# Will this change to a Trainium2 kernel pass its check?

The kernel runs 4 model parts in a row (deberta, fastc, griffin, zamba) on the 8 cores of one Trainium2 chip. It is written with Tile and Bass and kept as a source tree under src/, which a build step joins into one file. The check builds it, runs it in the instruction-level simulator with the race detector on, and compares the outputs with a reference. The source before the change passes.

## The change

~~~diff
--- a/src/common/consts.py
+++ b/src/common/consts.py
@@ -5,6 +5,7 @@
         CONST,
         [
             ("ident", (128, 128), BF),
+            ("twice", (128, 128), BF),
             ("rev", (128, 104), BF),
             ("ones", (128, 128), BF),
             ("ones32", (128, 128), F32),
@@ -25,5 +26,6 @@
         nc.vector.memset(k[name][:], value).then_inc(k.dve, 1)
     nc.vector.wait_ge(k.pool, 2)
     nc.vector.tensor_copy(out=k["rev"][0:104, :], in_=k["ident"][0:104, 0:104][:, ::-1]).then_inc(k.dve, 1)
-    return 0, 0, 4, 2
+    nc.vector.tensor_scalar(out=k["twice"][:], in0=ident, scalar1=2.0, scalar2=None, op0=mybir.AluOpType.mult).then_inc(k.dve, 1)
+    return 0, 0, 5, 2
 
--- a/src/common/mlp.py
+++ b/src/common/mlp.py
@@ -12,14 +12,16 @@
         mm.then_inc(k.upped, 1)
         nc.scalar.wait_ge(k.upped, b + h + 1)
         nc.scalar.activation(out=hid[:, h, :], in_=ps, func=func, bias=bias[:, h : h + 1]).then_inc(k.acted, 1)
-def down(k, n, b, blocks, weights, hid, bank, halves, T):
+def down(k, n, b, blocks, weights, hid, begin, halves, T):
     p, a, v, g = n
     nc = k.nc
     for i, (lo, w) in enumerate(halves):
+        out = k.bank(4 + i)[0:T, 0:w]
+        begin(out, slice(lo, lo + w))
         for h in range(blocks):
             if i == 0:
                 nc.tensor.wait_ge(k.acted, b + h + 1)
-            mm = nc.tensor.matmul(k.bank(bank + i)[0:T, 0:w], lhsT=hid[:, h, :], rhs=weights(h)[:, lo : lo + w], start=h == 0, stop=h == blocks - 1)
+            mm = nc.tensor.matmul(out, lhsT=hid[:, h, :], rhs=weights(h)[:, lo : lo + w], start=False, stop=h == blocks - 1)
         mm.then_inc(k.pe, 1)
     return p + len(halves), a, v, g
 
--- a/src/common/norm.py
+++ b/src/common/norm.py
@@ -1,19 +1,21 @@
 from concourse import mybir
 ALU = mybir.AluOpType
 ACT = mybir.ActivationFunctionType
-def add_rows(k, n, x, ps, res, halves, rows):
+def begin_rows(k, out, res, row, eye):
+    T = out.shape[0]
+    k.nc.tensor.matmul(out, lhsT=eye[0:T, 0:T], rhs=res, start=True, stop=False)
+    k.nc.tensor.matmul(out, lhsT=k["ones"][0:1, 0:T], rhs=row, start=False, stop=False)
+def begin_turned(k, out, xT, row):
+    T = out.shape[0]
+    k.nc.tensor.matmul(out, lhsT=k["ones"][0:1, 0:T], rhs=row, start=True, stop=False)
+    for c in range(xT.shape[1]):
+        k.nc.tensor.matmul(out[:, c * 128 : c * 128 + 128], lhsT=xT[:, c, :], rhs=k["ident"][:], start=False, stop=False)
+def stats(k, n, parts, first):
     p, a, v, g = n
-    nc, s = k.nc, k["stat"]
-    for i, (lo, w) in enumerate(halves):
-        nc.vector.wait_ge(k.pe, p + i + 1)
-        nc.vector.tensor_tensor(out=x[:, lo : lo + w], in0=ps[:, lo : lo + w], in1=res[:, lo : lo + w], op=ALU.add).then_inc(k.dve, 1)
-        nc.vector.wait_ge(k.dve, v + 2 * i + 1)
-        nc.vector.bn_stats(out=s[0:rows, 6 * i : 6 * i + 6], in_=x[:, lo : lo + w]).then_inc(k.dve, 1)
-    return p + len(halves), a, v + 2 * len(halves), g
-def stats(k, n, x, rows):
-    p, a, v, g = n
-    k.nc.vector.bn_stats(out=k["stat"][0:rows, 0:6], in_=x).then_inc(k.dve, 1)
-    return p, a, v + 1, g
+    for i, x in enumerate(parts):
+        k.nc.vector.wait_ge(k.pe, first + i)
+        k.nc.vector.bn_stats(out=k["stat"][0 : x.shape[0], 6 * i : 6 * i + 6], in_=x).then_inc(k.dve, 1)
+    return p, a, v + len(parts), g
 def deviation(k, n, parts, rows, eps):
     p, a, v, g = n
     nc, s = k.nc, k["stat"]
@@ -24,24 +26,50 @@
     nc.gpsimd.wait_ge(k.dve, v + 2)
     nc.gpsimd.tensor_tensor(out=s[0:rows, 15:16], in0=s[0:rows, 14:15], in1=k["half"][0:rows, 0:1], op=ALU.pow).then_inc(k.pool, 1)
     return p, a, v + 2, g + 1
-def center_turn(k, n, out, norm, x, rows, chunks, gain, bias):
+def center(k, n, norm, x, rows, width):
     p, a, v, g = n
-    nc, s, half = k.nc, k["stat"], chunks // 2
+    nc, s, half = k.nc, k["stat"], width // 256
     nc.vector.wait_ge(k.pool, g)
     for i in range(2):
         f = slice(128 * half * i, 128 * half * (i + 1))
-        nc.vector.tensor_scalar(out=norm[:, f], in0=x[:, f], scalar1=s[0:rows, 12:13], scalar2=s[0:rows, 15:16], op0=ALU.subtract, op1=ALU.mult).then_inc(k.dve, 1)
+        nc.vector.tensor_scalar(out=norm[:, f], in0=x(f), scalar1=s[0:rows, 12:13], scalar2=s[0:rows, 15:16], op0=ALU.subtract, op1=ALU.mult).then_inc(k.dve, 1)
         nc.tensor.wait_ge(k.dve, v + i + 1)
         for c in range(half):
             at = half * i + c
             mm = nc.tensor.transpose(k.bank16(4 + i)[:, c * rows : (c + 1) * rows], norm[:, at * 128 : at * 128 + 128], k["ident"][0:rows, 0:rows])
         mm.then_inc(k.pe, 1)
-    nc.vector.wait_ge(k.pe, p + 1)
-    nc.scalar.wait_ge(k.pe, p + 2)
+    return p + 2, a, v + 2, g
+def scale_turned(k, n, out, rows, chunks, gain, bias):
+    p, a, v, g = n
+    nc, half = k.nc, chunks // 2
+    nc.vector.wait_ge(k.pe, p - 1)
+    nc.scalar.wait_ge(k.pe, p)
     for c in range(half):
         ps, at = k.bank16(4)[:, c * rows : (c + 1) * rows], c
         nc.vector.tensor_scalar(out=out[:, at, :], in0=ps, scalar1=gain[:, at : at + 1], scalar2=bias[:, at : at + 1], op0=ALU.mult, op1=ALU.add).then_inc(k.dve, 1)
         ps, at = k.bank16(5)[:, c * rows : (c + 1) * rows], half + c
         nc.scalar.activation(out=out[:, at, :], in_=ps, func=ACT.Identity, scale=gain[:, at : at + 1], bias=bias[:, at : at + 1]).then_inc(k.act, 1)
-    return p + 2, a + half, v + 2 + half, g
+    return p, a + half, v + half, g
+def spread(k, n, out, row, bank):
+    p, a, v, g = n
+    nc, T = k.nc, out.shape[0]
+    width = row.shape[1]
+    for lo in range(0, width, 512):
+        w = min(512, width - lo)
+        mm = nc.tensor.matmul(k.bank(bank + lo // 512)[0:T, 0:w], lhsT=k["ones"][0:1, 0:T], rhs=row[:, lo : lo + w], start=True, stop=True)
+    mm.then_inc(k.pe, 1)
+    nc.scalar.wait_ge(k.pe, p + 1)
+    nc.scalar.copy(out=out, in_=k.ps[bank // 2][0:T, bank % 2 * 512 : bank % 2 * 512 + width]).then_inc(k.act, 1)
+    return p + 1, a + 1, v, g
+def finish_rows(k, n, out, x, tmp, gain, bias, parts):
+    p, a, v, g = n
+    nc, s = k.nc, k["stat"]
+    T = out.shape[0]
+    for f in parts:
+        nc.vector.scalar_tensor_tensor(out=tmp[:, f], in0=x(f), scalar=s[0:T, 12:13], in1=gain[:, f], op0=ALU.subtract, op1=ALU.mult).then_inc(k.dve, 1)
+    nc.vector.wait_ge(k.pool, g)
+    for i, f in enumerate(parts):
+        nc.vector.wait_ge(k.dve, v + i + 1)
+        nc.vector.scalar_tensor_tensor(out=out[:, f], in0=tmp[:, f], scalar=s[0:T, 15:16], in1=bias[:, f], op0=ALU.mult, op1=ALU.add).then_inc(k.dve, 1)
+    return p, a, v + 2 * len(parts), g
 
--- a/src/deberta/attention.py
+++ b/src/deberta/attention.py
@@ -1,5 +1,6 @@
 from src.common import heads
-from src.deberta.config import H, T
+from src.common.norm import begin_rows
+from src.deberta.config import H, HALVES, T
 def attend(k, n):
     pair = lambda name: (k[name + "0"], k[name + "1"])
     bias = k["cols0"][:, 12:18]
@@ -10,6 +11,8 @@
         if h == 10:
             counts.append(heads.turn_back(k, counts[-1], H, 0, k["mix"], k["mixT"], k["rev"], bias, T))
     heads.attend(k, 0, H, k["keys"], k["values"], k["qT"], pair("p"), pair("pt"), pair("s"), k["pos"], T, between)
+    for i, (lo, w) in enumerate(HALVES):
+        begin_rows(k, k.bank(i)[0:T, 0:w], k["x16"][0:T, lo : lo + w], k["row_bo"][:, lo : lo + w], k["ident"])
     n = heads.scale(k, counts[-1], 0, H, 1, k["mix"], T)
     return heads.turn_back(k, n, H, 1, k["mix"], k["mixT"], k["rev"], bias, T)
 
--- a/src/deberta/config.py
+++ b/src/deberta/config.py
@@ -9,4 +9,5 @@
 EPS = 1e-5
 FIRST = 0
 WK, WV, WQ, WO, UP, DOWN = 0, 1, 2, 3, 4, 8
+HALVES = ((0, 512), (512, 256))
 
--- a/src/deberta/ffn.py
+++ b/src/deberta/ffn.py
@@ -1,47 +1,31 @@
 from concourse import mybir
 from src.common import mlp, norm
-from src.deberta.config import C, D, DOWN, EPS, FF, FIRST, T, UP, WO
-ALU = mybir.AluOpType
+from src.deberta.config import C, D, DOWN, EPS, FF, FIRST, HALVES, T, UP, WO
 ACT = mybir.ActivationFunctionType
-HALVES = ((0, 512), (512, 256))
 BLOCKS = FF // 128
 def project(k, n, ws):
     p, a, v, g = n
-    nc, w, x1 = k.nc, ws.view(FIRST + WO, C, D), k["x1"][0:T, :]
-    nc.tensor.wait_ge(k.dve, v)
+    w = ws.view(FIRST + WO, C, D)
+    k.nc.tensor.wait_ge(k.dve, v)
     for i, (lo, width) in enumerate(HALVES):
         for c in range(C):
-            mm = nc.tensor.matmul(k.bank(i)[0:T, 0:width], lhsT=k["mixT"][:, c, :], rhs=w[:, c, lo : lo + width], start=c == 0, stop=c == C - 1)
+            mm = k.nc.tensor.matmul(k.bank(i)[0:T, 0:width], lhsT=k["mixT"][:, c, :], rhs=w[:, c, lo : lo + width], start=False, stop=c == C - 1)
         mm.then_inc(k.pe, 1)
-    nc.vector.wait_ge(k.pool, g)
-    r = k["r1"][0:T, :]
-    n = norm.add_rows(k, n, r, k.ps[0][0:T, 0:D], k["xres"][0:T, :], HALVES, T)
+    n = norm.spread(k, (p + 2, a, v, g), k["wide_gm"][0:T, :], k["row_gm"][:], 2)
+    return norm.spread(k, n, k["wide_bm"][0:T, :], k["row_bm"][:], 6)
+def normed(k, n):
+    n = norm.stats(k, n, [k.bank(i)[0:T, 0:w] for i, (_, w) in enumerate(HALVES)], n[0] - 3)
     n = norm.deviation(k, n, 2, T, EPS)
-    n = norm.center_turn(k, n, k["x1T"], k["norm"][0:T, :], r, T, C, k["cols0"][:, 18:24], k["cols0"][:, 24:30])
-    nc.gpsimd.wait_ge(k.dve, v + 8)
-    nc.gpsimd.tensor_tensor(out=x1, in0=k["norm"][0:T, :], in1=k["row_ga"][0:T, :], op=ALU.mult).then_inc(k.pool, 1)
-    nc.gpsimd.wait_ge(k.pool, g + 2)
-    nc.gpsimd.tensor_tensor(out=x1, in0=x1, in1=k["row_ba"][0:T, :], op=ALU.add).then_inc(k.pool, 1)
-    nc.gpsimd.wait_ge(k.pool, g + 3)
-    nc.gpsimd.tensor_tensor(out=x1, in0=x1, in1=k["row_bdown"][0:T, :], op=ALU.add).then_inc(k.pool, 1)
-    return n[0], n[1], n[2], g + 4
+    n = norm.center(k, n, k["norm"][0:T, :], lambda f: k.ps[0][0:T, f], T, D)
+    return norm.scale_turned(k, n, k["x1T"], T, C, k["cols0"][:, 18:24], k["cols0"][:, 24:30])
 def ffn(k, n, ws):
     w_up = lambda h: ws.view(FIRST + UP + h // C, C, D)[:, :, h % C * 128 : h % C * 128 + 128]
     w_down = lambda h: ws.view(FIRST + DOWN + h // C, C, D)[:, h % C, :]
     mlp.up(k, n, 0, BLOCKS, C, w_up, k["x1T"], k["hidT"], ACT.Gelu_apprx_tanh, k["cols0"][:, 30:54], T)
-    mlp.down(k, n, 0, BLOCKS, w_down, k["hidT"], 4, HALVES, T)
-    p, a, v, g = n
-    nc, r, s = k.nc, k["r1"][0:T, :], k["stat"]
-    nc.vector.wait_ge(k.pool, g)
-    n = norm.add_rows(k, n, r, k.ps[2][0:T, 0:D], k["x1"][0:T, :], HALVES, T)
+    begin = lambda out, f: norm.begin_turned(k, out, k["x1T"][:, f.start // 128 : f.stop // 128, :], k["row_bdown"][:, f])
+    n = mlp.down(k, n, 0, BLOCKS, w_down, k["hidT"], begin, HALVES, T)
+    n = norm.stats(k, n, [k.bank(4 + i)[0:T, 0:w] for i, (_, w) in enumerate(HALVES)], n[0] - 1)
     n = norm.deviation(k, n, 2, T, EPS)
-    for i, (lo, width) in enumerate(HALVES):
-        f = slice(lo, lo + width)
-        nc.vector.scalar_tensor_tensor(out=r[:, f], in0=r[:, f], scalar=s[0:T, 12:13], in1=k["row_gm"][0:T, f], op0=ALU.subtract, op1=ALU.mult).then_inc(k.dve, 1)
-    nc.vector.wait_ge(k.pool, g + 1)
-    for i, (lo, width) in enumerate(HALVES):
-        f = slice(lo, lo + width)
-        nc.vector.wait_ge(k.dve, v + 7 + i)
-        nc.vector.scalar_tensor_tensor(out=k["y0"][0:T, f], in0=r[:, f], scalar=s[0:T, 15:16], in1=k["row_bm"][0:T, f], op0=ALU.mult, op1=ALU.add).then_inc(k.dve, 1)
-    return p + 2, a, v + 10, g + 1
+    parts = [slice(0, 512), slice(512, 768)]
+    return norm.finish_rows(k, n, k["y0"][0:T, :], lambda f: k.ps[2][0:T, f], k["r1"][0:T, :], k["wide_gm"][0:T, :], k["wide_bm"][0:T, :], parts)
 
--- a/src/deberta/load.py
+++ b/src/deberta/load.py
@@ -1,8 +1,8 @@
 from concourse import bass
 from src.common.vectors import by128
-from src.deberta.config import D, EDGE, H, OWN, T
+from src.deberta.config import EDGE, H, OWN, T
 from src.deberta.plan import columns
-ROWS = (("row_bo", "b_o"), ("row_bdown", "b_down"), ("row_ga", "g_a"), ("row_ba", "b_a"), ("row_gm", "g_m"), ("row_bm", "b_m"))
+ROWS = (("row_bo", "b_o"), ("row_bdown", "b_down"), ("row_gm", "g_m"), ("row_bm", "b_m"))
 def windows(pid):
     return (EDGE, OWN, pid * OWN), (0, EDGE, (pid * OWN + 764) % 768), (EDGE + OWN, EDGE, (pid * OWN + OWN) % 768)
 def load_rows(k, done):
@@ -14,8 +14,7 @@
         src = by128(vector[:])
         nc.scalar.dma_start(out=k["vrows"][at : at + src.shape[0], :], in_=src).then_inc(k.got[1], 16)
     for name, src in ROWS:
-        row = k.ins["deberta_" + src][:]
-        nc.scalar.dma_start(out=k[name][0:T, :], in_=bass.AP(tensor=row.tensor, offset=0, ap=[[0, T], [1, D]])).then_inc(k.got[3], 16)
+        nc.scalar.dma_start(out=k[name][:], in_=k.ins["deberta_" + src].rearrange("(o f) -> o f", o=1)).then_inc(k.got[3], 16)
     done[(k.got[3], 16 * len(ROWS))] = [k[name][:] for name, _ in ROWS]
 def load_bias(k, done):
     nc, flat = k.nc, k.ins["deberta_pos_bias"]
--- a/src/deberta/plan.py
+++ b/src/deberta/plan.py
@@ -2,7 +2,7 @@
 from src.deberta.config import C, D, FF, H, OWN, T
 def place(k):
     k.place_all(GA, [("keys", (128, 8, C * OWN), BF), ("values", (128, C, D), BF)])
-    k.place_all(GB, [("pos", (128, H, D), BF)] + [(n, (128, D), BF) for n in ("row_bo", "row_bdown", "row_ga", "row_ba")])
+    k.place_all(GB, [("pos", (128, H, D), BF)] + [(n, (1, D), BF) for n in ("row_bo", "row_bdown", "row_gm", "row_bm")])
     k.place_all(LAST, [("stat", (128, 64), F32), ("y0", (128, D), BF), ("vrows", (128, 128), BF), ("vrows1", (128, 128), BF), ("vrows2", (128, 128), BF)])
     end = k.place_all(WORK, OWN_TENSORS)
     assert end <= LAST, end - WORK
@@ -10,7 +10,6 @@
 OWN_TENSORS = [
     ("x16", (128, D), BF),
     ("xT", (128, C, T), BF),
-    ("xres", (128, D), F32),
     ("keys_own", (128, C, OWN), BF),
     ("values_own", (128, D), BF),
     ("qT", (128, C, T), BF),
@@ -25,12 +24,11 @@
     ("r1", (128, D), F32),
     ("norm", (128, D), BF),
     ("x1T", (128, C, T), BF),
-    ("row_gm", (128, D), BF),
-    ("row_bm", (128, D), BF),
+    ("wide_gm", (128, D), F32),
+    ("wide_bm", (128, D), F32),
     ("hidT", (128, FF // 128, T), BF),
-    ("x1", (128, D), F32),
 ]
-MAIN = "x16 xT xres qT s0 s1 p0 p1 pt0 pt1 mix mixT r1 norm x1T x1 row_gm row_bm row_bo row_bdown row_ga row_ba hidT keys values pos y0"
+MAIN = "x16 qT s0 s1 p0 p1 pt0 pt1 mix mixT r1 norm x1T wide_gm wide_bm row_gm row_bm row_bo row_bdown hidT keys values pos y0"
 def loads(ins):
     w = lambda n: ins["deberta_w_" + n]
     out = [[(0, C, D, w(n)[:, :])] for n in ("k", "v", "q", "o")]
--- a/src/deberta/qkv.py
+++ b/src/deberta/qkv.py
@@ -55,14 +55,13 @@
 def queries(k, n, ws):
     p, a, v, g = n
     nc, b8 = k.nc, k["stat"][:, 56:62]
-    nc.gpsimd.tensor_tensor(out=k["xres"][0:T, :], in0=k["x16"][0:T, :], in1=k["row_bo"][0:T, :], op=ALU.add).then_inc(k.pool, 1)
     nc.vector.tensor_scalar(out=b8, in0=k["cols0"][:, 6:12], scalar1=0.125, scalar2=None, op0=ALU.mult).then_inc(k.dve, 1)
     nc.vector.wait_ge(k.dve, v + 1)
+    nc.tensor.wait_ge(ws.sem[WQ], 16)
     for half, ps in enumerate(by_feature(k, ws.view(FIRST + WQ, C, D), 0, T, 4)):
         m = slice(3 * half, 3 * half + 3)
         nc.vector.wait_ge(k.pe, p + half + 1)
         bias = b8[:, m].unsqueeze(2).to_broadcast([128, 3, T])
         nc.vector.scalar_tensor_tensor(out=k["qT"][:, m, :], in0=ps[:, :, ::-1], scalar=0.125, in1=bias, op0=ALU.mult, op1=ALU.add).then_inc(k.dve, 1)
-    nc.tensor.wait_ge(k.dve, v + 3)
-    return p + 2, a, v + 3, g + 1
+    return p + 2, a, v + 3, g
 
--- a/src/schedule.py
+++ b/src/schedule.py
@@ -59,15 +59,16 @@
         n = build_consts(k)
         n = d_qkv.turn_x(k, n)
         n = d_qkv.keys_values(k, n, ws, done)
-        close(k, done, n, "ident rev ones ones32 half cols0 x16 xT vrows w0 w1 banks0 banks1 banks3")
+        n = d_qkv.queries(k, n, ws)
+        close(k, done, n, "ident twice rev ones ones32 half cols0 stat x16 xT qT vrows w0 w1 w2 banks0 banks1 banks2 banks3")
     gather(k, k["keys"][:], k["keys_own"][:].rearrange("p m t -> p (m t)"), "R p f -> S p R f")
     gather(k, k["values"][:], k["values_own"][0:96, :], "R (c i) f -> S (R i) c f", c=6)
     with section(k, "d_main") as done:
-        n = d_qkv.queries(k, (0, 0, 0, 0), ws)
-        n = d_attention.attend(k, n)
+        n = d_attention.attend(k, (0, 0, 0, 0))
         n = d_ffn.project(k, n, ws)
+        n = d_ffn.normed(k, n)
         n = d_ffn.ffn(k, n, ws)
-        close(k, done, n, d_plan.MAIN + " ident rev half cols0 stat w2 w3 w4 w5 w6 w7 w8 w9 w10 w11 banks0 banks1 banks2 banks3")
+        close(k, done, n, d_plan.MAIN + " ident rev ones half cols0 stat w3 w4 w5 w6 w7 w8 w9 w10 w11 banks0 banks1 banks2 banks3")
     gather(k, k["y0all"][:, :], k["y0"][4:100, :], "R p f -> S (R p) f")
     k.nc.sync.dma_start(out=k.outs[0][:, :], in_=k["y0all"][:, :])
 def fastc(k, ws):
~~~

## Review

How does src/schedule.py order the sections, the gathers and the calls of deberta?

~~~text
$ cat -n src/schedule.py | sed -n '1,80p'
1	from src.common import exchange
2	from src.common.arena import BF, Kit
3	from src.common.consts import build_consts, place_consts
4	from src.common.exchange import gather
5	from src.common.section import close, section
6	from src.common.stream import Stream
7	from src.common.vectors import load_rows, turn_rows
8	from src.deberta import attention as d_attention
9	from src.deberta import ffn as d_ffn
10	from src.deberta import load as d_load
11	from src.deberta import plan as d_plan
12	from src.deberta import qkv as d_qkv
13	from src.fastc import attention as f_attention
14	from src.fastc import conv as f_conv
15	from src.fastc import ffn as f_ffn
16	from src.fastc import finish as f_finish
17	from src.fastc import load as f_load
18	from src.fastc import plan as f_plan
19	from src.fastc import qkv as f_qkv
20	from src.fastc.config import F1DOWN, F1UP, F2DOWN, F2UP
21	from src.griffin import gates as g_gates
22	from src.griffin import handover as g_handover
23	from src.griffin import inproj as g_inproj
24	from src.griffin import load as g_load
25	from src.griffin import mlp as g_mlp
26	from src.griffin import outproj as g_outproj
27	from src.griffin import plan as g_plan
28	from src.zamba import conv as z_conv
29	from src.zamba import inproj as z_inproj
30	from src.zamba import load as z_load
31	from src.zamba import outproj as z_outproj
32	from src.zamba import plan as z_plan
33	from src.zamba import ssd as z_ssd
34	LANDING = ("keys", "values", "f_keys", "f_values", "g_h", "g_x1", "g_ua", "g_ub", "g_sa", "g_sb", "g_x2", "g_ss8", "g_hid", "z_x", "z_v", "z_ss", "y3all")
35	def run(tc, ins, outs, stack):
36	    k = Kit(tc, ins, outs, stack)
37	    place_consts(k)
38	    ws = Stream(k)
39	    d_plan.place(k)
40	    f_plan.place(k)
41	    g_plan.place(k)
42	    z_plan.place(k)
43	    for i in range(3):
44	        k.t[f"y{i}all"] = k.nc.dram_tensor(f"y{i}all", list(outs[i].shape), BF)
45	    stack.enter_context(tc.manual_schedule())
46	    with exchange.open_exchange(k, [k[n] for n in (*LANDING, "y0all", "y1all", "y2all")]):
47	        deberta(k, ws)
48	        fastc(k, ws)
49	        griffin(k, ws)
50	        zamba(k, ws)
51	def deberta(k, ws):
52	    loads = d_plan.loads(k.ins)
53	    with section(k, "d_keys") as done:
54	        d_load.load_rows(k, done)
55	        for i, parts in enumerate(loads):
56	            if i == 3:
57	                d_load.load_bias(k, done)
58	            ws.load(i, parts, done)
59	        n = build_consts(k)
60	        n = d_qkv.turn_x(k, n)
61	        n = d_qkv.keys_values(k, n, ws, done)
62	        close(k, done, n, "ident rev ones ones32 half cols0 x16 xT vrows w0 w1 banks0 banks1 banks3")
63	    gather(k, k["keys"][:], k["keys_own"][:].rearrange("p m t -> p (m t)"), "R p f -> S p R f")
64	    gather(k, k["values"][:], k["values_own"][0:96, :], "R (c i) f -> S (R i) c f", c=6)
65	    with section(k, "d_main") as done:
66	        n = d_qkv.queries(k, (0, 0, 0, 0), ws)
67	        n = d_attention.attend(k, n)
68	        n = d_ffn.project(k, n, ws)
69	        n = d_ffn.ffn(k, n, ws)
70	        close(k, done, n, d_plan.MAIN + " ident rev half cols0 stat w2 w3 w4 w5 w6 w7 w8 w9 w10 w11 banks0 banks1 banks2 banks3")
71	    gather(k, k["y0all"][:, :], k["y0"][4:100, :], "R p f -> S (R p) f")
72	    k.nc.sync.dma_start(out=k.outs[0][:, :], in_=k["y0all"][:, :])
73	def fastc(k, ws):
74	    for i, parts in enumerate(f_plan.loads(k.ins)):
75	        ws.load(12 + i, parts)
76	    f_load.vectors(k, k["vrows1"])
77	    f_load.row_vectors(k)
78	    f_load.edge_mask(k)
79	    f_load.rope_tables(k, k["fropein"])
80	    f_load.diagonals(k)
~~~

src/schedule.py shows d_keys, two gathers, then d_main. Which semaphores and banks do turn_x, keys_values and queries in src/deberta/qkv.py use, and which counts do they hand on?

~~~text
$ cat -n src/deberta/qkv.py | sed -n '1,67p'
1	from concourse import mybir
2	from src.deberta.config import C, D, EDGE, FIRST, OWN, T, WK, WQ, WV
3	ALU = mybir.AluOpType
4	VECTORS = 54
5	def turn_x(k, n):
6	    p, a, v, g = n
7	    nc = k.nc
8	    ps, cols = k.bank16(7)[:, 0 : C * T], k.bank16(6)[:, 0:VECTORS]
9	    nc.tensor.wait_ge(k.pool, g)
10	    nc.tensor.wait_ge(k.got[0], 48)
11	    for c in range(C):
12	        mm = nc.tensor.transpose(ps[:, c * T : c * T + T], k["x16"][0:T, c * 128 : c * 128 + 128], k["ident"][0:T, 0:T])
13	    mm.then_inc(k.pe, 1)
14	    nc.vector.wait_ge(k.pe, p + 1)
15	    nc.vector.tensor_copy(out=k["xT"][:], in_=ps.rearrange("p (c t) -> p c t", t=T)).then_inc(k.dve, 1)
16	    nc.tensor.wait_ge(k.got[1], 96)
17	    nc.tensor.transpose(cols, k["vrows"][0:VECTORS, :], k["ident"][0:VECTORS, 0:VECTORS]).then_inc(k.pe, 1)
18	    nc.vector.wait_ge(k.pe, p + 2)
19	    nc.vector.tensor_copy(out=k["cols0"][:, 0:VECTORS], in_=cols).then_inc(k.dve, 1)
20	    return p + 2, a, v + 2, g
21	def by_feature(k, w, lo, n, bank):
22	    nc, out = k.nc, []
23	    for half in range(2):
24	        ps = k.bank(bank + half)[:, 0 : 3 * n].rearrange("p (m t) -> p m t", t=n)
25	        for m in range(3):
26	            for c in range(C):
27	                f = (3 * half + m) * 128
28	                mm = nc.tensor.matmul(ps[:, m, :], lhsT=w[:, c, f : f + 128], rhs=k["xT"][:, c, lo : lo + n], start=c == 0, stop=c == C - 1)
29	        mm.then_inc(k.pe, 1)
30	        out.append(ps)
31	    return out
32	def keys_values(k, n, ws, done):
33	    p, a, v, g = n
34	    nc = k.nc
35	    nc.tensor.wait_ge(k.dve, v - 1)
36	    nc.tensor.wait_ge(ws.sem[WK], 16)
37	    nc.vector.wait_ge(k.dve, v)
38	    for half, ps in enumerate(by_feature(k, ws.view(FIRST + WK, C, D), EDGE, OWN, 0)):
39	        m = slice(3 * half, 3 * half + 3)
40	        bias = k["cols0"][:, m].unsqueeze(2).to_broadcast([128, 3, OWN])
41	        nc.vector.wait_ge(k.pe, p + half + 1)
42	        nc.vector.tensor_tensor(out=k["keys_own"][:, m, :], in0=ps, in1=bias, op=ALU.add).then_inc(k.dve, 1)
43	    nc.tensor.wait_ge(ws.sem[WV], 16)
44	    w = ws.view(FIRST + WV, C, D)
45	    for i, (lo, width) in enumerate(((0, 512), (512, 256))):
46	        ps = k.bank(2 + i)[0:OWN, 0:width]
47	        for c in range(C):
48	            mm = nc.tensor.matmul(ps, lhsT=k["xT"][:, c, EDGE : EDGE + OWN], rhs=w[:, c, lo : lo + width], start=c == 0, stop=c == C - 1)
49	        mm.then_inc(k.pe, 1)
50	        nc.scalar.wait_ge(k.pe, p + 3 + i)
51	        nc.scalar.copy(out=k["values_own"][0:OWN, lo : lo + width], in_=ps).then_inc(k.act, 1)
52	    done[(k.dve, v + 2)] = [k["keys_own"][:]]
53	    done[(k.act, a + 2)] = [k["values_own"][:]]
54	    return p + 4, a + 2, v + 2, g
55	def queries(k, n, ws):
56	    p, a, v, g = n
57	    nc, b8 = k.nc, k["stat"][:, 56:62]
58	    nc.gpsimd.tensor_tensor(out=k["xres"][0:T, :], in0=k["x16"][0:T, :], in1=k["row_bo"][0:T, :], op=ALU.add).then_inc(k.pool, 1)
59	    nc.vector.tensor_scalar(out=b8, in0=k["cols0"][:, 6:12], scalar1=0.125, scalar2=None, op0=ALU.mult).then_inc(k.dve, 1)
60	    nc.vector.wait_ge(k.dve, v + 1)
61	    for half, ps in enumerate(by_feature(k, ws.view(FIRST + WQ, C, D), 0, T, 4)):
62	        m = slice(3 * half, 3 * half + 3)
63	        nc.vector.wait_ge(k.pe, p + half + 1)
64	        bias = b8[:, m].unsqueeze(2).to_broadcast([128, 3, T])
65	        nc.vector.scalar_tensor_tensor(out=k["qT"][:, m, :], in0=ps[:, :, ::-1], scalar=0.125, in1=bias, op0=ALU.mult, op1=ALU.add).then_inc(k.dve, 1)
66	    nc.tensor.wait_ge(k.dve, v + 3)
67	    return p + 2, a, v + 3, g + 1
~~~

Which banks does attend in src/common/heads.py write, and which waits guard banks 0 and 1 before the new begin_rows writes?

~~~text
$ cat -n src/common/heads.py | sed -n '1,80p'
1	from concourse import mybir
2	ALU = mybir.AluOpType
3	ACT = mybir.ActivationFunctionType
4	E = 64
5	N = 96
6	B = 6
7	def attend(k, q, heads, keys, values, qT, p, pt, neg, pos, T, between):
8	    nc, st = k.nc, k["stat"]
9	    per = heads // 2
10	    psum = lambda h: k.ps[h % 2][0:T, :].rearrange("p (r x) -> p r x", x=128)[:, :, 0:N]
11	    turned = lambda h: k.bank16(4 + h % 2)[:, 0 : B * T].rearrange("p (c t) -> p c t", t=T)
12	    def score(h):
13	        m, at = h // 2, E * (h % 2)
14	        for half in range(2):
15	            r = slice(4 * half, 4 * half + 4)
16	            mm = nc.tensor.matmul(psum(h)[:, r, :], lhsT=qT[at : at + E, m, :], rhs=keys[at : at + E, r, m * N : m * N + N], start=True, stop=True)
17	        mm.then_inc(k.scored, 1)
18	    def maximum(h):
19	        top = st[0:T, h : h + 1]
20	        nc.vector.wait_ge(k.scored, q + h + 1)
21	        if pos is None:
22	            op = nc.vector.tensor_reduce(out=top, in_=psum(h), axis=mybir.AxisListType.XY, op=ALU.max, negate=True)
23	        else:
24	            by_core = lambda ap: ap.rearrange("p (r x) -> p r x", x=N)
25	            op = nc.vector.tensor_tensor_reduce(
26	                out=by_core(neg[h % 2][0:T, :]), in0=psum(h), in1=by_core(pos[0:T, h, :]), scale=-1.0, scalar=3e38, op0=ALU.add, op1=ALU.min, accum_out=top
27	            )
28	        op.then_inc(k.topped, 1)
29	    def exponential(h):
30	        blocks = lambda ap: ap.rearrange("p r (c i) -> p r c i", i=16)
31	        src = psum(h) if pos is None else neg[h % 2][0:T, :].rearrange("p (r x) -> p r x", x=N)
32	        out = p[h % 2][0:T, :].rearrange("p (c r i) -> p r c i", c=B, r=8)
33	        nc.scalar.wait_ge(k.topped, q + h + 1)
34	        nc.scalar.activation(
35	            out=out, in_=blocks(src), func=ACT.Exp, bias=st[0:T, h : h + 1], scale=1.0 if pos is None else -1.0, accum_out=st[0:T, 16 + h : 17 + h]
36	        ).then_inc(k.exped, 1)
37	    def turn(h):
38	        nc.tensor.wait_ge(k.exped, q + h + 1)
39	        for c in range(B):
40	            mm = nc.tensor.transpose(turned(h)[:, c, :], p[h % 2][0:T, c * 128 : c * 128 + 128], k["ident"][0:T, 0:T])
41	        mm.then_inc(k.turned, 1)
42	    def mix(h):
43	        out = k.bank(6 + h // per)[0:T, (h % per) * E : (h % per) * E + E]
44	        nc.tensor.wait_ge((k.copied0, k.copied1)[h % 2], q // 2 + h // 2 + 1)
45	        for c in range(B):
46	            mm = nc.tensor.matmul(out, lhsT=pt[h % 2][:, c, :], rhs=values[:, c, h * E : h * E + E], start=c == 0, stop=c == B - 1)
47	        mm.then_inc(k.mixed, 1)
48	    score(0)
49	    score(1)
50	    maximum(0)
51	    maximum(1)
52	    exponential(0)
53	    for h in range(heads):
54	        turn(h)
55	        if h + 2 < heads:
56	            score(h + 2)
57	        if h:
58	            mix(h - 1)
59	        if h % 2 == 0:
60	            nc.vector.wait_ge(k.turned, q + h + 1)
61	            nc.vector.tensor_copy(out=pt[0][:], in_=turned(h)).then_inc(k.copied0, 1)
62	        if h + 2 < heads:
63	            maximum(h + 2)
64	        if h + 1 < heads:
65	            exponential(h + 1)
66	        if h % 2:
67	            nc.scalar.wait_ge(k.turned, q + h + 1)
68	            nc.scalar.copy(out=pt[1][:], in_=turned(h)).then_inc(k.copied1, 1)
69	        between(h)
70	    mix(heads - 1)
71	def scale(k, n, q, heads, i, mix, T):
72	    p, a, v, g = n
73	    nc, st, per = k.nc, k["stat"], heads // 2
74	    by_head = lambda ap: ap.rearrange("p (h e) -> p h e", e=E)
75	    at = per * i
76	    nc.vector.wait_ge(k.exped, q + at + per)
77	    nc.vector.reciprocal(out=st[0:T, 40 + at : 40 + at + per], in_=st[0:T, 16 + at : 16 + at + per]).then_inc(k.dve, 1)
78	    nc.vector.wait_ge(k.mixed, q + at + per)
79	    nc.vector.wait_ge(k.dve, v + 1)
80	    wide = st[0:T, 40 + at : 40 + at + per].unsqueeze(2).to_broadcast([T, per, E])
~~~

src/common/heads.py lines 10 to 18 show score writing k.ps[h % 2] and lines 20, 33, 38 and 44 counted waits. Hazards so far: score banks 0 and 1, the w2 section release, and counts. What do lines 80 to 94 of it order in scale and turn_back?

~~~text
$ cat -n src/common/heads.py | sed -n '80,94p'
80	    wide = st[0:T, 40 + at : 40 + at + per].unsqueeze(2).to_broadcast([T, per, E])
81	    nc.vector.tensor_tensor(out=by_head(mix[0:T, at * E : (at + per) * E]), in0=by_head(k.bank(6 + i)[0:T, 0 : per * E]), in1=wide, op=ALU.mult).then_inc(k.dve, 1)
82	    return p, a, v + 2, g
83	def turn_back(k, n, heads, i, mix, mixT, turn, bias, T):
84	    p, a, v, g = n
85	    nc, per = k.nc, heads // 4
86	    ps = k.bank16(6 + i)[:, 0 : per * T].rearrange("p (m t) -> p m t", t=T)
87	    m = slice(per * i, per * i + per)
88	    nc.tensor.wait_ge(k.dve, v)
89	    for j in range(per):
90	        mm = nc.tensor.transpose(ps[:, j, :], mix[0:T, (per * i + j) * 128 : (per * i + j) * 128 + 128], turn[0:T, 0:T])
91	    mm.then_inc(k.pe, 1)
92	    nc.vector.wait_ge(k.pe, p + 1)
93	    nc.vector.tensor_tensor(out=mixT[:, m, :], in0=ps, in1=bias[:, m].unsqueeze(2).to_broadcast([128, per, T]), op=ALU.add).then_inc(k.dve, 1)
94	    return p + 1, a, v + 1, g
~~~

src/schedule.py lines 53 and 62 open and close sections with name lists. What do section and close in src/common/section.py do with those name lists?

~~~text
$ cat -n src/common/section.py | sed -n '1,11p'
1	from contextlib import contextmanager
2	@contextmanager
3	def section(k, name):
4	    done = {}
5	    with k.tc.tile_critical(name=name, done=done):
6	        yield done
7	def close(k, done, n, names):
8	    tensors = [k[name] for name in names.split()]
9	    for sem, count in zip((k.pe, k.act, k.dve, k.pool), n):
10	        if count:
11	            done.setdefault((sem, count), []).extend(t[:] for t in tensors)
~~~

section.py lines 8 to 11 attach every named tensor to each nonzero final count. The change adds the constant twice to the CONST table after ident. What is the whole of src/common/consts.py, its sizes and its waits?

~~~text
$ cat -n src/common/consts.py | sed -n '1,28p'
1	from concourse import mybir
2	from src.common.arena import BF, CONST, F32
3	def place_consts(k):
4	    end = k.place_all(
5	        CONST,
6	        [
7	            ("ident", (128, 128), BF),
8	            ("rev", (128, 104), BF),
9	            ("ones", (128, 128), BF),
10	            ("ones32", (128, 128), F32),
11	            ("half", (128, 8), F32),
12	            ("cols0", (128, 128), F32),
13	            ("cols1", (128, 128), F32),
14	            ("cols2", (128, 128), F32),
15	            ("edge", (128, 2), F32),
16	        ],
17	    )
18	    assert end <= CONST + 4096, end
19	def build_consts(k):
20	    nc, ident = k.nc, k["ident"][:]
21	    nc.gpsimd.memset(ident, 0.0).then_inc(k.pool, 1)
22	    nc.gpsimd.wait_ge(k.pool, 1)
23	    nc.gpsimd.affine_select(out=ident, in_=ident, pattern=[[-1, 128]], compare_op=mybir.AluOpType.not_equal, fill=1.0, base=0, channel_multiplier=1).then_inc(k.pool, 1)
24	    for name, value in (("ones", 1.0), ("ones32", 1.0), ("half", -0.5)):
25	        nc.vector.memset(k[name][:], value).then_inc(k.dve, 1)
26	    nc.vector.wait_ge(k.pool, 2)
27	    nc.vector.tensor_copy(out=k["rev"][0:104, :], in_=k["ident"][0:104, 0:104][:, ::-1]).then_inc(k.dve, 1)
28	    return 0, 0, 4, 2
~~~

What do mlp.up and mlp.down wait for, and which banks does up use?

~~~text
$ cat -n src/common/mlp.py | sed -n '1,24p'
1	def up(k, n, b, blocks, chunks, weights, xT, hid, func, bias, T):
2	    p, a, v, g = n
3	    nc = k.nc
4	    nc.tensor.wait_ge(k.dve, v)
5	    nc.tensor.wait_ge(k.act, a)
6	    for h in range(blocks):
7	        ps, w = k.bank(h % 4)[:, 0:T], weights(h)
8	        if h >= 4:
9	            nc.tensor.wait_ge(k.acted, b + h - 3)
10	        for c in range(chunks):
11	            mm = nc.tensor.matmul(ps, lhsT=w[:, c, :], rhs=xT[:, c, :], start=c == 0, stop=c == chunks - 1)
12	        mm.then_inc(k.upped, 1)
13	        nc.scalar.wait_ge(k.upped, b + h + 1)
14	        nc.scalar.activation(out=hid[:, h, :], in_=ps, func=func, bias=bias[:, h : h + 1]).then_inc(k.acted, 1)
15	def down(k, n, b, blocks, weights, hid, bank, halves, T):
16	    p, a, v, g = n
17	    nc = k.nc
18	    for i, (lo, w) in enumerate(halves):
19	        for h in range(blocks):
20	            if i == 0:
21	                nc.tensor.wait_ge(k.acted, b + h + 1)
22	            mm = nc.tensor.matmul(k.bank(bank + i)[0:T, 0:w], lhsT=hid[:, h, :], rhs=weights(h)[:, lo : lo + w], start=h == 0, stop=h == blocks - 1)
23	        mm.then_inc(k.pe, 1)
24	    return p + len(halves), a, v, g
~~~

mlp.py decides the bank hazard: lines 4, 5 and 7 show up waiting for dve v and act a, then using banks 0 to 3, so the copies that fill wide_gm and wide_bm and the reads of center end first. Which waits inside deviation in src/common/norm.py guard stat columns 12 to 16 before center and finish_rows read them?

~~~text
$ cat -n src/common/norm.py | sed -n '1,46p'
1	from concourse import mybir
2	ALU = mybir.AluOpType
3	ACT = mybir.ActivationFunctionType
4	def add_rows(k, n, x, ps, res, halves, rows):
5	    p, a, v, g = n
6	    nc, s = k.nc, k["stat"]
7	    for i, (lo, w) in enumerate(halves):
8	        nc.vector.wait_ge(k.pe, p + i + 1)
9	        nc.vector.tensor_tensor(out=x[:, lo : lo + w], in0=ps[:, lo : lo + w], in1=res[:, lo : lo + w], op=ALU.add).then_inc(k.dve, 1)
10	        nc.vector.wait_ge(k.dve, v + 2 * i + 1)
11	        nc.vector.bn_stats(out=s[0:rows, 6 * i : 6 * i + 6], in_=x[:, lo : lo + w]).then_inc(k.dve, 1)
12	    return p + len(halves), a, v + 2 * len(halves), g
13	def stats(k, n, x, rows):
14	    p, a, v, g = n
15	    k.nc.vector.bn_stats(out=k["stat"][0:rows, 0:6], in_=x).then_inc(k.dve, 1)
16	    return p, a, v + 1, g
17	def deviation(k, n, parts, rows, eps):
18	    p, a, v, g = n
19	    nc, s = k.nc, k["stat"]
20	    nc.vector.wait_ge(k.dve, v)
21	    nc.vector.bn_aggr(out=s[0:rows, 12:14], in_=s[0:rows, 0 : 6 * parts]).then_inc(k.dve, 1)
22	    nc.vector.wait_ge(k.dve, v + 1)
23	    nc.vector.tensor_scalar(out=s[0:rows, 14:15], in0=s[0:rows, 13:14], scalar1=eps, scalar2=None, op0=ALU.add).then_inc(k.dve, 1)
24	    nc.gpsimd.wait_ge(k.dve, v + 2)
25	    nc.gpsimd.tensor_tensor(out=s[0:rows, 15:16], in0=s[0:rows, 14:15], in1=k["half"][0:rows, 0:1], op=ALU.pow).then_inc(k.pool, 1)
26	    return p, a, v + 2, g + 1
27	def center_turn(k, n, out, norm, x, rows, chunks, gain, bias):
28	    p, a, v, g = n
29	    nc, s, half = k.nc, k["stat"], chunks // 2
30	    nc.vector.wait_ge(k.pool, g)
31	    for i in range(2):
32	        f = slice(128 * half * i, 128 * half * (i + 1))
33	        nc.vector.tensor_scalar(out=norm[:, f], in0=x[:, f], scalar1=s[0:rows, 12:13], scalar2=s[0:rows, 15:16], op0=ALU.subtract, op1=ALU.mult).then_inc(k.dve, 1)
34	        nc.tensor.wait_ge(k.dve, v + i + 1)
35	        for c in range(half):
36	            at = half * i + c
37	            mm = nc.tensor.transpose(k.bank16(4 + i)[:, c * rows : (c + 1) * rows], norm[:, at * 128 : at * 128 + 128], k["ident"][0:rows, 0:rows])
38	        mm.then_inc(k.pe, 1)
39	    nc.vector.wait_ge(k.pe, p + 1)
40	    nc.scalar.wait_ge(k.pe, p + 2)
41	    for c in range(half):
42	        ps, at = k.bank16(4)[:, c * rows : (c + 1) * rows], c
43	        nc.vector.tensor_scalar(out=out[:, at, :], in0=ps, scalar1=gain[:, at : at + 1], scalar2=bias[:, at : at + 1], op0=ALU.mult, op1=ALU.add).then_inc(k.dve, 1)
44	        ps, at = k.bank16(5)[:, c * rows : (c + 1) * rows], half + c
45	        nc.scalar.activation(out=out[:, at, :], in_=ps, func=ACT.Identity, scale=gain[:, at : at + 1], bias=bias[:, at : at + 1]).then_inc(k.act, 1)
46	    return p + 2, a + half, v + 2 + half, g
~~~

norm.py lines 20 to 25 chain bn_aggr, the epsilon add and the power by counts. section.py line 5 opens tc.tile_critical with a done map, and d_main restarts its counts at zero. Where do the docs describe tile_critical and the done map?

~~~text
$ grep -rnE 'tile_critical|done=' docs
(library or docs, not printed)
~~~

The grep pointed to docs/trainium-docs/programming-models/02-tile.md lines 118 to 160. What does a section wait for at entry, and how do done values count?

~~~text
$ cat -n docs/trainium-docs/programming-models/02-tile.md | sed -n '116,166p'
(library or docs, not printed)
~~~

The tile page says that values count from section entry and that, with done=, a body instruction is ordered after prior work on whatever tensors it touches. Open: partial accumulation in begin_turned with start False on 128 columns of a group started over 512. What do the docs say on accumulation groups, start flags and PSUM reads across banks?

~~~text
$ grep -rnE 'start=False|accumulation group|stop=False|cross(es|ing)? (a |the )?(PSUM )?bank|bank boundar' docs
(library or docs, not printed)
~~~

The grep pointed to docs/trainium-docs/memories/02-psum.md lines 156 to 170 for the group check. Does that check reject the two open groups in banks 0 and 1 or the 128-column pieces of begin_turned?

~~~text
$ cat -n docs/trainium-docs/memories/02-psum.md | sed -n '100,175p'
(library or docs, not printed)
~~~

The PSUM page closes the group check: banks 0 and 1 each hold one group, and ones times row sets every column before the 128-column pieces. heads.py line 26 (a vector operation) reads k.ps over 8 blocks of 128, so over both banks. Activations that read over both banks and bn_stats limits stay open at low weight. Does the changed kernel pass?

## Verdict

1. The change starts the residual sums in PSUM, moves queries into d_keys, loads four rows onto one partition and drops xres, x1, xT's place in d_main's list and the tensor engine's closing wait in queries.
2. Banks 0 and 1: begin_rows follows mix(11) on the tensor engine. turn(11) waited exped 12 (heads.py 38), whose activation waited topped 12 (33), so the vector reads of both score buffers are over.
3. Groups: each bank holds one; turn_back writes bank 7, up starts after the center reads (mlp.py 4). ones times row sets every column before begin_turned adds 128-column pieces, so the group check of 02-psum.md stays quiet.
4. wide_gm and wide_bm: up waits act 5 (mlp.py 5), and vector waits pe 9 later, so finish_rows sees both copies. up writes banks 2 and 3 only after act 5; bank 6 and 7 reads ended at dve 6, awaited by project.
5. qT without its tensor wait: where a section has done=, later code that depends on how its body used a listed tensor is held until the listed counts are reached (02-tile.md), and d_keys lists qT, stat, w2 and banks2. Counts: dve 5+2+2+3=12, pe 2+4+2=8.
6. d_main: pe 1+1+2+2+2+2=10, act 2+3=5, dve 6+2+2+2+3+2+2+4=23, pool 2, matching the returned values. stat is chained in deviation (norm.py 20 to 25).
7. Memory: CONST gains 256 bytes; WORK trades 9216 removed bytes against at most 6144 added.
8. Heaviest open risks: bf16 rounding of x1T as residual, and bn_stats or copies reading PSUM. Both likely hold.

Forecast: passes.

## The check

~~~text
tile_stack_deberta_fastc_griffin_zamba.py: 42 modules, 1527 lines
Relative error of output 0 in the simulator: 3.781e-03
Relative error of output 1 in the simulator: 5.087e-03
Relative error of output 2 in the simulator: 7.839e-03
Relative error of output 3 in the simulator: 8.977e-03
1 passed
~~~

## What the pass rests on

The changed kernel passed, with relative errors of 3.781e-03 to 8.977e-03. The statistics of normed now read PSUM sums directly, guarded by the first count handed to stats, n[0] - 3 in the changed ffn.py. What does the check report if that count is one too low?

The count n[0] - 3 in normed equals pe 3, the end of the first half of project; stats waits for it before bn_stats reads bank 0, and for pe 4 before bank 1. begin_rows has opened those groups and the WO matmuls close them with stop. With n[0] - 4 the vector engine waits only for pe 2, already reached when turn_back ended, so bn_stats should read bank 0 while the tensor engine is still adding to it.

~~~diff
--- a/src/deberta/ffn.py
+++ b/src/deberta/ffn.py
@@ -14,7 +14,7 @@
     n = norm.spread(k, (p + 2, a, v, g), k["wide_gm"][0:T, :], k["row_gm"][:], 2)
     return norm.spread(k, n, k["wide_bm"][0:T, :], k["row_bm"][:], 6)
 def normed(k, n):
-    n = norm.stats(k, n, [k.bank(i)[0:T, 0:w] for i, (_, w) in enumerate(HALVES)], n[0] - 3)
+    n = norm.stats(k, n, [k.bank(i)[0:T, 0:w] for i, (_, w) in enumerate(HALVES)], n[0] - 4)
     n = norm.deviation(k, n, 2, T, EPS)
     n = norm.center(k, n, k["norm"][0:T, :], lambda f: k.ps[0][0:T, f], T, D)
     return norm.scale_turned(k, n, k["x1T"], T, C, k["cols0"][:, 18:24], k["cols0"][:, 24:30])
~~~

The check should fail in the simulator: likely the group check reports a read of bank 0 in the middle of an accumulation group, or else the race detector reports a RaceCondition between bn_stats and the matmuls.

~~~text
tile_stack_deberta_fastc_griffin_zamba.py: 42 modules, 1527 lines
E   concourse.bass_interp.WorkerRaceCondition: Worker process crashed during simulation: 1 (exit code 1), 2 (exit code 1), 3 (exit code 1), 4 (exit code 1), 5 (exit code 1), 6 (exit code 1), 7 (exit code 1), 8 (exit code 1)
E   Worker 1 raised bass_rust.PsumBankConflict: PSUM bank conflict (core 0): DVE READ(banks0) and the earlier PE WRITE(banks0) both use PSUM bank 0, partitions 0-31, and nothing orders them: the earlier instruction is PE instruction #271 and engine DVE is only synchronized with PE instructions through #269. Two engines may not access one 2048-byte PSUM bank within the same 32-partition quadrant at the same time, reads included and whether or not their bytes overlap (here partitions 0-103 on PE and 0-103 on DVE): the bank is one single-ported RAM per partition and the hardware does not arbitrate. On trn2 the NEFF runs to completion and NRT reports TRAINIUM_NC_ERROR_TYPE_PSUM_COLLISION (NRT_EXEC_COMPLETED_WITH_ERR, code 1004), a colliding read can return corrupted data and a colliding Activation or DVE write is mostly dropped; measured for every pairing of a PE write, an Activation read or write and a DVE read or write in one block, clean across quadrants and across banks. Order the two with a semaphore wait, or put them on different banks. (neuron-cc's scheduler fences such pairs, in 
E   Prior Instruction I-727 :  PE Matmult out=[dt.float32@banks0_set:[[1024, 104], [1, 512]]] in=[dt.bfloat16@timed_kernel/w3_107_set+768:[[4608, 128], [1, 512]], dt.bfloat16@timed_kernel/mixT_140_set+104:[[624, 128], [1, 104]]] start_tensor_calc=False stop_tensor_calc=False tile_size=(128, 128) tile_position=(0, 0)  layer=timed_kernel
E   Current Instruction I-747 : DVE BNStats wait:S[count_pe]>=10 out=[dt.float32@timed_kernel/stat_123_set:[[64, 104], [1, 6]]] in=[dt.float32@banks0_set:[[1024, 104], [1, 512]]]  update:S[count_dve]++1 layer=timed_kernel
E   Prior WRITE AP: PhysicalAccessPattern(ap=[[1024, 104], [1, 512]], offset=0, dtype=dt.float32, dynamic_ap_info=None, memref='banks0', memsetref='banks0_set', shape_register=None, bass_ap=None)
E   Current READ AP: PhysicalAccessPattern(ap=[[1024, 104], [1, 512]], offset=0, dtype=dt.float32, dynamic_ap_info=None, memref='banks0', memsetref='banks0_set', shape_register=None, bass_ap=None)
E   Prior Instruction Traceback:
E     File "test_sim_stack_deberta_fastc_griffin_zamba.py", line 1161, in test_tile_stack_deberta_fastc_griffin_zamba
E       _rtest()
E     File "test_sim_stack_deberta_fastc_griffin_zamba.py", line 867, in test_tile_stack_deberta_fastc_griffin_zamba
E       _ret = tile_stack_deberta_fastc_griffin_zamba_kernel(tc, ins, outs)
E     File "src/main.py:11, in tile_stack_deberta_fastc_griffin_zamba_kernel
E       schedule__run(tc, ins, outs, stack)
E     File "src/schedule.py:47, in schedule__run
E       schedule__deberta(k, ws)
E     File "src/schedule.py:68, in schedule__deberta
E       n = deberta_ffn__project(k, n, ws)
E     File "src/deberta/ffn.py:12, in deberta_ffn__project
E       mm = k.nc.tensor.matmul(k.bank(i)[0:deberta_config__T, 0:width], lhsT=k["mixT"][:, c, :], rhs=w[:, c, lo : lo + width], start=False, stop=c == deberta_config__C - 1)
E   Current Instruction Traceback:
E     File "test_sim_stack_deberta_fastc_griffin_zamba.py", line 1161, in test_tile_stack_deberta_fastc_griffin_zamba
E       _rtest()
E     File "test_sim_stack_deberta_fastc_griffin_zamba.py", line 867, in test_tile_stack_deberta_fastc_griffin_zamba
E       _ret = tile_stack_deberta_fastc_griffin_zamba_kernel(tc, ins, outs)
E     File "src/main.py:11, in tile_stack_deberta_fastc_griffin_zamba_kernel
E       schedule__run(tc, ins, outs, stack)
E     File "src/schedule.py:47, in schedule__run
E       schedule__deberta(k, ws)
E     File "src/schedule.py:69, in schedule__deberta
E       n = deberta_ffn__normed(k, n)
E     File "src/deberta/ffn.py:17, in deberta_ffn__normed
E       n = common_norm__stats(k, n, [k.bank(i)[0:deberta_config__T, 0:w] for i, (_, w) in enumerate(deberta_config__HALVES)], n[0] - 4)
E     File "src/common/norm.py:17, in common_norm__stats
E       k.nc.vector.bn_stats(out=k["stat"][0 : x.shape[0], 6 * i : 6 * i + 6], in_=x).then_inc(k.dve, 1)
E   (The other workers' errors are in this exception's `raised`, and on stderr.)
1 failed
~~~

## Why

In the changed src/deberta/ffn.py, project ends each half of its sum, in banks 0 and 1, with an increment of count_pe on the last matmul of that half. In normed, stats waits for n[0] - 3, the count of the first half, and for one more before the second, so bn_stats reads finished sums. With both waits one lower, BNStats waited for count_pe >= 10 (8 from d_keys plus 2), and worker 1 raised PsumBankConflict on banks0 against a Matmult of project. That run isolates these counts; the moved queries, begin_turned and the spread rows were in the passing run but were not tested apart. Before the change and in the passing version, the vector read of each project half waited for that half's final count; the version waiting for one less failed.

Read before the verdict: src/schedule.py:1-80, src/deberta/qkv.py:1-67, src/common/heads.py:1-80, src/common/heads.py:80-94, src/common/section.py:1-11, src/common/consts.py:1-28, src/common/mlp.py:1-24, src/common/norm.py:1-46, docs/trainium-docs/programming-models/02-tile.md:116-166, docs/trainium-docs/memories/02-psum.md:100-175.
